# Will this change to a Trainium2 kernel pass its check?

The kernel runs 3 model parts in a row (loftr, wavlm, wan) on the 8 cores of one Trainium2 chip. It is written with Tile and Bass and kept as a source tree under src/, which a build step joins into one file. The check builds it, runs it in the instruction-level simulator with the race detector on, and compares the outputs with a reference. The source before the change passes.

## The change

~~~diff
--- a/src/common/arena.py
+++ b/src/common/arena.py
@@ -32,14 +32,24 @@
     top = max(e for _, e, _ in placed)
     assert top <= SBUF_BYTES, f"the plan needs {top} bytes of a partition"
     return {b.name: s for s, _, b in placed}, top
+class Live(dict):
+    def __init__(self, bufs):
+        super().__init__()
+        self.bufs, self.stage = bufs, "start"
+    def __getitem__(self, name):
+        b = self.bufs.get(name)
+        assert b is None or at(b.first) <= at(self.stage) <= at(b.last), f"{name} in {self.stage}: planned for {b.first} ... {b.last}"
+        return super().__getitem__(name)
 class Arena:
     def __init__(self, tc, pool, psum, bufs):
         self.tc, self.pool, self.banks = tc, pool, psum
         self.bufs = {b.name: b for b in bufs}
         assert len(self.bufs) == len(bufs), "two buffers of one name"
         self.offsets, self.top = place(bufs)
+        self.live = Live(self.bufs)
     def sbuf(self, name, rows=None):
         b = self.bufs[name]
+        assert at(b.first) <= at(self.live.stage) <= at(b.last), f"{name} taken in {self.live.stage}: planned for {b.first} ... {b.last}"
         shape = [rows or b.rows, *b.shape]
         return self.pool.tile(shape, b.dtype, name=name.replace(".", "_"), tag=name, bufs=b.bufs, offset=self.offsets[name])
     def psum(self, shape, dtype=F32, kind="one"):
--- a/src/common/halves.py
+++ b/src/common/halves.py
@@ -2,14 +2,14 @@
 from src.common.types import ALU, BF16
 ROWS = 64
 HALVES = ((0, slice(0, 64)), (1, slice(64, 128)))
-def project(k, ps, lhs, rhs, bias=None):
+def project(k, ps, lhs, rhs, bias=None, stop=True):
     pairs = [([x] * 2, [rhs(i, 0), rhs(i, 1)]) for i, x in enumerate(lhs)]
     if bias:
         pick, row = bias
         pairs.insert(0, ([pick] * 2, [row(0), row(1)]))
     for i, (left, right) in enumerate(pairs):
         for h, p in HALVES:
-            k.nc.tensor.matmul(ps[p, :], left[h], right[h], start=i == 0, stop=i == len(pairs) - 1)
+            k.nc.tensor.matmul(ps[p, :], left[h], right[h], start=i == 0 and bias is not None, stop=stop and i == len(pairs) - 1)
 def stats(k, chunks, eps, name):
     nc = k.nc
     raw = k.small(name + "_raw", [128, len(chunks), nc.vector.BN_STATS_DIM])
--- a/src/common/kernel.py
+++ b/src/common/kernel.py
@@ -11,7 +11,7 @@
         self.arena = Arena(tc, pool, psum, bufs)
         self.scratch = scratch
         self.sbuf, self.psum = self.arena.sbuf, self.arena.psum
-        self.live = {}
+        self.live = self.arena.live
         self.pids = {q: q.partition_id() for q in (self.nc.sync, self.nc.scalar)}
         self.pid = self.pids[self.nc.sync]
         self.exchange = Exchange(self, exchanges)
--- a/src/loftr/attention.py
+++ b/src/loftr/attention.py
@@ -1,4 +1,5 @@
 from src.common.types import ACT, ALU
+from src.common.warm import NS
 from src.loftr.config import FLOOR, PAIRS, TILES, TOKENS
 def by_tile(ap):
     lead = " ".join("abcd"[: len(ap.shape) - 1])
@@ -50,6 +51,7 @@
         a.scores(unit)
     for unit in range(3, 2 * TILES):
         a.scores(unit)
+        k.warm.fill(NS)
         a.values(unit - 3)
         if unit == TILES + 2:
             a.divide(0)
--- a/src/schedule.py
+++ b/src/schedule.py
@@ -48,26 +48,26 @@
     "loftr.kv": (qkv.keys_and_values,),
     "loftr.q": (
         opened("loftr.y"), load("loftr.w_mup", "loftr.w_mdown", "wavlm.w_q", "wavlm.w_k", "wavlm.w_v", "wavlm.w_o"),
-        batch("middle", "sync", wavlm_load.gains, wan_load.memory), qkv.queries, turn_vectors, rope.tables, fill(3),
+        batch("middle", "sync", wavlm_load.gains, wan_load.memory), qkv.queries, fill(6),
     ),
     "loftr.attn": (attention.attend,),
     "loftr.out": (mlp.out_projection,),
     "loftr.up": (tables(GELU), mlp.up),
-    "loftr.down": (mlp.down, tables(LOGS), opened("wavlm.mix"), fill(6)),
+    "loftr.down": (mlp.down, tables(LOGS), opened("wavlm.mix"), turn_vectors, rope.tables, fill(3)),
     "wavlm.qkv": (load("wavlm.w_up", "wavlm.w_down", "wan.w_mod", "wan.w_ck"), wavlm_qkv.qkv, wavlm_out.load_residual),
     "wavlm.attn": (wavlm_attention.attend, mlp.output, opened("wavlm.h2"), load("wan.w_cv"), memory.columns, fill(3)),
     "wavlm.out": (wavlm_out.out_projection,),
     "wavlm.gather": (
         wavlm_out.gather_rows, opened("wavlm.parts"), load("wan.w_q", "wan.w_k", "wan.w_v"), wavlm_out.residual_rows,
-        memory.keys, tables(GELU), fill(2),
+        memory.keys, tables(GELU), fill(1),
     ),
     "wavlm.mlp": (wavlm_mlp.mlp, close, opened("wan.x")),
     "wan.mod": (tables(EXPS), mod.modulation, tables(LOGS)),
-    "wan.memory": (memory.values,),
+    "wan.memory": (fill(2),),
     "wavlm.reduce": (wavlm_mlp.reduce,),
     "wavlm.end": (),
     "wan.x": (enter.enter, opened("wan.stats"), load("wan.w_o")),
-    "wan.values": (fill(6),),
+    "wan.values": (memory.values,),
     "wan.qk": (mod.gains, wan_qkv.inputs, wan_qkv.queries_keys, rope.send_stats, enter.residual),
     "wan.v": (
         memory.scale_keys, memory.send, enter.send_output, close, load("wan.w_cq"), opened("wan.mix"),
@@ -77,7 +77,7 @@
     "wan.attn": (wan_attention.attend, wavlm_mlp.output, opened("wan.h2"), load("wan.w_co", "wan.w_up")),
     "wan.gates": (mod.gates, fill(3)),
     "wan.out": (load("wan.w_down"), wan_out.out_projection),
-    "wan.queries": (cross.queries,),
+    "wan.queries": (cross.queries, wan_out.out_residual),
     "wan.cross": (cross.cross,),
     "wan.crossout": (wan_out.cross_out,),
     "wan.gather": (wan_out.gather_rows, opened("wan.parts"), tables(GELU), fill(4)),
@@ -95,6 +95,7 @@
     ):
         k = Kernel(tc, ins, outs, pool, psum, scratch, PLAN, LOADS, EXCHANGES)
         for stage in STAGES:
+            k.live.stage = stage
             with tc.nc.named_scope(stage):
                 for work in WORK[stage]:
                     work(k)
--- a/src/wan/attention.py
+++ b/src/wan/attention.py
@@ -3,10 +3,11 @@
 from src.common.pipeline import pipelined
 from src.common.softmax import Softmax
 from src.common.types import BF16
+from src.common.warm import NS
 class Attention:
     def __init__(self, k):
         self.k, self.mix, self.soft = k, k.sbuf("wan.mix"), Softmax(k, 1, "wan_soft")
-        self.ps, self.p, self.total, self.pT = {}, {}, {}, {}
+        self.ps, self.p, self.total, self.turned, self.pT = {}, {}, {}, {}, {}
     def scores(self, u):
         k, t, (h, i) = self.k, self.k.live, divmod(u, 4)
         self.ps[u] = ps = k.psum([128, 1, 512])
@@ -22,8 +23,12 @@
             k.nc.tensor.transpose(turned[:, key, :], p[:, 0, key * 128 : (key + 1) * 128], k.consts.ident)
         if i == 0:
             self.pT[h] = k.sbuf("wan.pT")
-        copy = k.nc.vector.tensor_copy if u % 2 else k.nc.scalar.copy
-        copy(self.pT[h][:, :, i * 128 : (i + 1) * 128], turned[:])
+        self.turned[u] = turned
+        k.warm.fill(2 * NS)
+    def copy(self, u):
+        h, i = divmod(u, 4)
+        copy = self.k.nc.scalar.copy if u % 3 else self.k.nc.vector.tensor_copy
+        copy(self.pT[h][:, :, i * 128 : (i + 1) * 128], self.turned.pop(u)[:])
     def values(self, u):
         k, (h, i) = self.k, divmod(u, 4)
         if i < 3:
@@ -33,7 +38,7 @@
         k.nc.scalar.copy(self.mix[:, :, h, :], ps[:].rearrange("p (s t) -> p s t", s=8))
 def attend(k):
     a = Attention(k)
-    pipelined(8, (0, a.scores), (1, a.exponents), (2, a.turn), (4, a.values))
+    pipelined(8, (0, a.scores), (1, a.exponents), (3, a.copy), (2, a.turn), (4, a.values))
     received = k.live["wan.mix_all"][:].rearrange("p (r h) t -> p r (h t)", h=2)
     k.exchange.send(0, SWAP_COLUMNS, a.mix[:].rearrange("p s h t -> p s (h t)"), received)
     k.exchange.close()
--- a/src/wan/cross.py
+++ b/src/wan/cross.py
@@ -3,27 +3,30 @@
 from src.common.norm import inverse_root
 from src.common.pipeline import pipelined
 from src.common.softmax import Softmax
-from src.common.types import ACT, ALU, BF16
+from src.common.types import ACT, ALU, AX
+from src.common.warm import NS
 from src.wan.config import D, EPS, SCALE, TILES
-from src.wan.out import column, project, slots
+from src.wan.out import Project, chunk, column, slots
 def queries(k):
     nc, t = k.nc, k.live
     x2T, cq, t["wan.cqT"] = k.sbuf("wan.x2T"), k.sbuf("wan.cq"), k.sbuf("wan.cqT")
-    for c, copy in enumerate((nc.vector.tensor_copy, nc.scalar.copy)):
-        copy(x2T[:, c, :, :], halves.turn(k, t["wan.x2b"][:, 384 * c : 384 * c + 384], 3)[:])
     sums, gain = k.small("wan_cq_sums", [128, 2]), k.small("wan_cq_gain", [128, TILES])
     nc.vector.tensor_tensor(gain[:], k.vectors["wan_g_cqn"], k.vectors["wan_g_ckn"], ALU.mult)
-    def emit(c, ps):
-        junk, at = k.sbuf("wan.junk"), slice(384 * c, 384 * c + 384)
-        nc.vector.tensor_copy(cq[:, at], ps[:])
-        nc.scalar.activation(junk[:], ps[:], ACT.Square, accum_out=sums[:, c : c + 1])
+    project = Project(k, "cq")
+    for step, copy in enumerate((nc.scalar.copy, nc.scalar.copy)):
+        copy(x2T[:, step, :, :], halves.turn(k, t["wan.x2b"][:, chunk(step)], 3)[:])
+        lhs = [(f, column(x2T, slot)) for slot, f in slots() if slot[0] == step]
+        for c in range(2):
+            ps = project.add(c, lhs, first=step == 0, last=step == 1)
+            if step:
+                nc.vector.tensor_copy(cq[:, chunk(c)], ps[:])
+                nc.scalar.activation(k.sbuf("wan.junk")[:], ps[:], ACT.Square, accum_out=sums[:, c : c + 1])
+    for c in range(2):
         out = halves.by_half(t["wan.cqT"][:, c, :, :])
-        nc.vector.tensor_tensor(out, halves.by_half(halves.turn(k, cq[:, at], 3)[:]), halves.spread(gain[:], 6, 3 * c, 3), ALU.mult)
-    project(k, "cq", [(f, column(x2T, slot)) for slot, f in slots()], emit)
+        nc.vector.tensor_tensor(out, halves.by_half(halves.turn(k, cq[:, chunk(c)], 3)[:]), halves.spread(gain[:], 6, 3 * c, 3), ALU.mult)
     scale, ps = k.small("wan_cq_scale", [128, 1]), k.psum([128, 2])
     nc.tensor.matmul(ps[:], k.consts.pair_mean, sums[:], start=True, stop=True)
-    nc.vector.tensor_copy(sums[:], ps[:])
-    nc.vector.tensor_tensor(scale[:], sums[:, 0:1], sums[:, 1:2], ALU.add)
+    nc.vector.reduce_sum(scale[:], ps[:], axis=AX.X)
     inverse_root(k, scale[:], scale[:], EPS, 2.0 / D)
     nc.vector.tensor_scalar_mul(scale[:], scale[:], SCALE)
     t["wan.cscale"] = scale
@@ -31,7 +34,7 @@
     def __init__(self, k):
         self.k, self.soft = k, Softmax(k, 1, "wan_csoft")
         self.keys = k.live["wan.ck_all"][:].rearrange("p r h m -> p (r h) m")
-        self.ps, self.p, self.total, self.pT, self.out = {}, {}, {}, {}, {}
+        self.ps, self.p, self.total, self.turned, self.pT, self.out = {}, {}, {}, {}, {}, {}
     def heads(self, u):
         c, j = divmod(u, 3)
         return [(h, p, 6 * h + 3 * c + j, (c, j, h)) for h, p in halves.HALVES]
@@ -45,8 +48,11 @@
     def turn(self, u):
         k, p = self.k, self.p.pop(u)
         self.soft.divide(p, self.total.pop(u))
-        self.pT[u] = k.sbuf("wan.cpT")
-        k.nc.vector.tensor_copy(self.pT[u][:], halves.turn(k, p[:, 0, :], 2)[:])
+        self.turned[u] = halves.turn(k, p[:, 0, :], 2)
+        k.warm.fill(NS)
+    def copy(self, u):
+        self.pT[u] = self.k.sbuf("wan.cpT")
+        self.k.nc.scalar.copy(self.pT[u][:], self.turned.pop(u)[:])
     def values(self, u):
         k, (c, j), pT = self.k, divmod(u, 3), self.pT.pop(u)
         if j == 0:
@@ -59,5 +65,5 @@
 def cross(k):
     k.live["wan.cmix"] = k.sbuf("wan.cmix")
     a = Cross(k)
-    pipelined(6, (0, a.scores), (1, a.exponents), (2, a.turn), (3, a.values))
+    pipelined(6, (0, a.scores), (1, a.exponents), (2, a.turn), (2, a.copy), (3, a.values))
 
--- a/src/wan/out.py
+++ b/src/wan/out.py
@@ -9,35 +9,47 @@
 def column(tile, slot):
     c, j, h = slot
     return tile[:, c, j, 64 * h : 64 * h + 64]
-def project(k, name, lhs, emit):
-    w, rows, row = k.live["wan.w_" + name], k.live["wan.rows"], ROW_BIASES.index("b_" + name)
-    for c in range(2):
-        at = [slice(HALF * h + 384 * c, HALF * h + 384 * c + 384) for h in range(2)]
-        ps, bias = k.psum([128, 384]), (row_pick(k, N_ROWS, row, TOKENS), lambda h: rows[0:N_ROWS, at[h]])
-        halves.project(k, ps, [x for _, x in lhs], lambda i, h: w[:, lhs[i][0], at[h]], bias)
-        emit(c, ps)
+class Project:
+    def __init__(self, k, name):
+        self.k, self.w, self.row = k, k.live["wan.w_" + name], ROW_BIASES.index("b_" + name)
+        self.ps = [k.psum([128, 384]), k.psum([128, 384])]
+    def add(self, c, lhs, first=True, last=True):
+        k, at = self.k, [slice(HALF * h + 384 * c, HALF * h + 384 * c + 384) for h in range(2)]
+        rows = k.live["wan.rows"]
+        bias = (row_pick(k, N_ROWS, self.row, TOKENS), lambda h: rows[0:N_ROWS, at[h]]) if first else None
+        halves.project(k, self.ps[c], [x for _, x in lhs], lambda i, h: self.w[:, lhs[i][0], at[h]], bias, stop=last)
+        return self.ps[c]
+def chunk(c):
+    return slice(384 * c, 384 * c + 384)
 def out_projection(k):
     nc, t = k.nc, k.live
     t["wan.x2"], t["wan.x2b"] = x2, x2b = k.sbuf("wan.x2"), k.sbuf("wan.x2b")
-    def emit(c, ps):
-        at = slice(384 * c, 384 * c + 384)
+    project, lhs = Project(k, "o"), [(f, t["wan.mix_all"][:, f, :]) for f in range(TILES)]
+    for c in range(2):
+        at, ps = chunk(c), project.add(c, lhs)
         nc.vector.tensor_tensor(x2[:, at], ps[:], t["wan.gate2"][:, at], ALU.mult)
-        nc.vector.tensor_tensor(x2[:, at], x2[:, at], t["wan.res"][:, at], ALU.add)
-        nc.scalar.copy(x2b[:, at], x2[:, at])
-    project(k, "o", [(f, t["wan.mix_all"][:, f, :]) for f in range(TILES)], emit)
+        nc.vector.tensor_tensor(x2b[:, at], x2[:, at], t["wan.res"][:, at], ALU.add)
+def out_residual(k):
+    for c in range(2):
+        x2 = k.live["wan.x2"][:, chunk(c)]
+        k.nc.vector.tensor_tensor(x2, x2, k.live["wan.res"][:, chunk(c)], ALU.add)
 def cross_out(k):
     nc, t = k.nc, k.live
     t["wan.x3"], t["wan.x3n"] = x3, x3n = k.sbuf("wan.x3"), k.sbuf("wan.x3n")
-    at = [slice(0, 384), slice(384, 768)]
-    lhs = [(f, column(t["wan.cmix"], slot)) for slot, f in slots()]
-    project(k, "co", lhs, lambda c, ps: nc.vector.tensor_tensor(x3[:, at[c]], ps[:], t["wan.x2"][:, at[c]], ALU.add))
-    mean, rstd = halves.stats(k, [x3[:, a] for a in at], EPS, "wan_ln2")
-    for a in at:
-        normalize(k, x3n[:, a], x3[:, a], mean, rstd)
+    project = Project(k, "co")
+    for step in range(2):
+        lhs = [(f, column(t["wan.cmix"], slot)) for slot, f in slots() if slot[0] == step]
+        for c in range(2):
+            ps = project.add(c, lhs, first=step == 0, last=step == 1)
+            if step:
+                nc.vector.tensor_tensor(x3[:, chunk(c)], ps[:], t["wan.x2"][:, chunk(c)], ALU.add)
+    mean, rstd = halves.stats(k, [x3[:, chunk(c)] for c in range(2)], EPS, "wan_ln2")
+    for c in range(2):
+        normalize(k, x3n[:, chunk(c)], x3[:, chunk(c)], mean, rstd)
 def gather_rows(k):
     nc, t, h2 = k.nc, k.live, k.sbuf("wan.h2")
     for c in range(2):
-        ps, tmp = halves.turn(k, t["wan.x3n"][:, 384 * c : 384 * c + 384], 3), k.sbuf("wan.h2t")
+        ps, tmp = halves.turn(k, t["wan.x3n"][:, chunk(c)], 3), k.sbuf("wan.h2t")
         out = halves.by_half(h2[:, c, :].rearrange("p (j c) -> p j c", j=3))
         gain, bias = t["wan.gain4"][:], t["wan.mod"][:, 36:48]
         nc.vector.tensor_tensor(tmp[:], halves.by_half(ps[:]), halves.spread(gain, 6, 3 * c, 3), ALU.mult)
--- a/src/wan/plan.py
+++ b/src/wan/plan.py
@@ -4,10 +4,10 @@
 WEIGHTS = [
     Buf("wan.w_mod", (TILES, 1152), BF16, "loftr.attn", "wan.mod"),
     Buf("wan.w_ck", (TILES, 256), BF16, "loftr.down", "wavlm.gather"),
-    Buf("wan.w_cv", (TILES, 256), BF16, "loftr.down", "wan.memory"),
+    Buf("wan.w_cv", (TILES, 256), BF16, "loftr.down", "wan.values"),
     Buf("wan.w_q", (TILES, 256), BF16, "wavlm.qkv", "wan.qk"),
     Buf("wan.w_k", (TILES, 256), BF16, "wavlm.qkv", "wan.qk"),
-    Buf("wan.w_v", (TILES, 256), BF16, "wavlm.qkv", "wan.v"),
+    Buf("wan.w_v", (TILES, 256), BF16, "wavlm.qkv", "wan.rope"),
     Buf("wan.w_o", (TILES, D), BF16, "wavlm.mlp", "wan.out"),
     Buf("wan.w_cq", (TILES, D), BF16, "wan.qk", "wan.queries"),
     Buf("wan.w_co", (TILES, D), BF16, "wan.attn", "wan.crossout"),
@@ -16,9 +16,9 @@
 ]
 EARLY = [
     Buf("wan.rows", (D,), BF16, "start", "wan.reduce"),
-    Buf("wan.cos_in", (4, 64), BF16, "start", "loftr.q"),
-    Buf("wan.sin_in", (4, 64), BF16, "start", "loftr.q"),
-    Buf("wan.twice", (4, 64, 2), BF16, "start", "loftr.q", bufs=2),
+    Buf("wan.cos_in", (4, 64), BF16, "start", "loftr.down"),
+    Buf("wan.sin_in", (4, 64), BF16, "start", "loftr.down"),
+    Buf("wan.twice", (4, 64, 2), BF16, "start", "loftr.down", bufs=2),
     Buf("wan.cosT", (512,), BF16, "loftr.q", "wan.rope"),
     Buf("wan.sinT", (512,), BF16, "loftr.q", "wan.rope"),
     Buf("wan.mem", (2, D), BF16, "loftr.q", "wavlm.attn"),
@@ -34,22 +34,22 @@
     Buf("wan.cstat", (MEMORY,), F32, "wavlm.gather", "wan.x"),
     Buf("wan.cstat_all", (MEMORY,), F32, "wavlm.mlp", "wan.v"),
     Buf("wan.crk", (MEMORY,), F32, "wan.v", "wan.v"),
-    Buf("wan.ck_all", (8, 2, MEMORY), BF16, "wan.qk", "wan.cross"),
-    Buf("wan.cv_all", (8, 2, 256), BF16, "wan.qk", "wan.cross"),
+    Buf("wan.ck_all", (8, 2, MEMORY), BF16, "wan.x", "wan.cross"),
+    Buf("wan.cv_all", (8, 2, 256), BF16, "wan.x", "wan.cross"),
 ]
 SELF = [
     Buf("wan.xn", (384,), BF16, "wan.x", "wan.x"),
     Buf("wan.x", (3, 128), BF16, "wan.x", "wan.x"),
     Buf("wan.xT", (8, 6 * TOKENS), BF16, "wavlm.mlp", "wan.qk"),
-    Buf("wan.hT", (TILES, 512), BF16, "wan.qk", "wan.v"),
+    Buf("wan.hT", (TILES, 512), BF16, "wan.qk", "wan.rope"),
     Buf("wan.sq", (2, 512), BF16, "wan.qk", "wan.qk", bufs=2),
     Buf("wan.qg", (2, 512), BF16, "wan.qk", "wan.v"),
     Buf("wan.kg", (2, 512), BF16, "wan.qk", "wan.v"),
     Buf("wan.v", (4, 256), BF16, "wan.v", "wan.attn"),
     Buf("wan.stat_q", (4,), F32, "wan.qk", "wan.v"),
     Buf("wan.stat_k", (512,), F32, "wan.qk", "wan.v"),
-    Buf("wan.stat_q_all", (8, 4), F32, "wan.qk", "wan.rope"),
-    Buf("wan.stat_k_all", (512,), F32, "wan.qk", "wan.rope"),
+    Buf("wan.stat_q_all", (8, 4), F32, "wan.x", "wan.rope"),
+    Buf("wan.stat_k_all", (512,), F32, "wan.x", "wan.rope"),
     Buf("wan.rk", (512,), F32, "wan.rope", "wan.rope"),
     Buf("wan.rq", (4,), F32, "wan.rope", "wan.attn"),
     Buf("wan.t1", (512,), BF16, "wan.v", "wan.v", bufs=2),
@@ -59,10 +59,10 @@
     Buf("wan.p", (1, 512), BF16, "wan.attn", "wan.attn", bufs=3),
     Buf("wan.pT", (4, 512), BF16, "wan.attn", "wan.attn", bufs=2),
     Buf("wan.mix", (8, 2, TOKENS), BF16, "wan.attn", "wan.out"),
-    Buf("wan.mix_all", (16, TOKENS), BF16, "wan.attn", "wan.out"),
+    Buf("wan.mix_all", (16, TOKENS), BF16, "wan.v", "wan.out"),
 ]
 CROSS = [
-    Buf("wan.res", (HALF,), BF16, "wan.v", "wan.out"),
+    Buf("wan.res", (HALF,), BF16, "wan.qk", "wan.queries"),
     Buf("wan.x2", (HALF,), F32, "wan.out", "wan.crossout"),
     Buf("wan.x2b", (HALF,), BF16, "wan.out", "wan.queries"),
     Buf("wan.x2T", (2, 3, 128), BF16, "wan.queries", "wan.queries"),
@@ -76,12 +76,12 @@
     Buf("wan.x3n", (HALF,), BF16, "wan.crossout", "wan.gather"),
     Buf("wan.h2t", (3, 2, TOKENS), BF16, "wan.gather", "wan.gather", bufs=2),
     Buf("wan.h2", (2, 6 * TOKENS), BF16, "wan.gather", "wan.up"),
-    Buf("wan.h2a", (8, 6 * TOKENS), BF16, "wan.out", "wan.up"),
-    Buf("wan.h2b", (8, 6 * TOKENS), BF16, "wan.out", "wan.up"),
+    Buf("wan.h2a", (8, 6 * TOKENS), BF16, "wan.attn", "wan.up"),
+    Buf("wan.h2b", (8, 6 * TOKENS), BF16, "wan.attn", "wan.up"),
     Buf("wan.hid", (HTILES, 512), BF16, "wan.up", "wan.down"),
     Buf("wan.part", (4, D), BF16, "wan.down", "wan.reduce"),
-    Buf("wan.parts_a", (2, D), BF16, "wan.up", "wan.reduce"),
-    Buf("wan.parts_b", (2, D), BF16, "wan.up", "wan.reduce"),
+    Buf("wan.parts_a", (2, D), BF16, "wan.gather", "wan.reduce"),
+    Buf("wan.parts_b", (2, D), BF16, "wan.gather", "wan.reduce"),
     Buf("wan.last", (384,), F32, "wan.reduce", "wan.reduce", bufs=2),
     Buf("wan.y", (2, 384), BF16, "wan.reduce", "wan.end"),
     Buf("wan.y_all", (4, D), BF16, "wan.down", "wan.end"),
--- a/src/wavlm/attention.py
+++ b/src/wavlm/attention.py
@@ -2,10 +2,11 @@
 from src.common.pipeline import pipelined
 from src.common.softmax import Softmax
 from src.common.types import BF16
+from src.common.warm import NS
 class Attention:
     def __init__(self, k):
         self.k, self.mix, self.soft = k, k.sbuf("wavlm.mix"), Softmax(k, 2, "wavlm_soft")
-        self.ps, self.p, self.total, self.pT = {}, {}, {}, {}
+        self.ps, self.p, self.total, self.turned, self.pT = {}, {}, {}, {}, {}
     def scores(self, u):
         k, t, (b, i) = self.k, self.k.live, divmod(u, 2)
         self.ps[u] = ps = k.psum([128, 2, 2, 128])
@@ -25,7 +26,11 @@
                 k.nc.tensor.transpose(turned[:, key, head, :], p[:, head, key * 128 : (key + 1) * 128], k.consts.ident)
         if i == 0:
             self.pT[b] = k.sbuf("wavlm.pT")
-        k.nc.scalar.copy(self.pT[b][:, :, :, i, :], turned[:])
+        self.turned[u] = turned
+        k.warm.fill(NS)
+    def copy(self, u):
+        b, i = divmod(u, 2)
+        self.k.nc.scalar.copy(self.pT[b][:, :, :, i, :], self.turned.pop(u)[:])
     def values(self, u):
         k, (b, i) = self.k, divmod(u, 2)
         if i == 0:
@@ -38,7 +43,7 @@
             k.nc.vector.tensor_copy(out, ps[p, head, :].rearrange("p (i m) -> p i m", i=2))
 def attend(k):
     a = Attention(k)
-    pipelined(4, (0, a.scores), (1, a.exponents), (2, a.turn), (3, a.values))
+    pipelined(4, (0, a.scores), (1, a.exponents), (2, a.turn), (2, a.copy), (3, a.values))
     k.exchange.send(0, SWAP_COLUMNS, a.mix[:])
     k.exchange.close()
 
--- a/src/wavlm/plan.py
+++ b/src/wavlm/plan.py
@@ -31,7 +31,7 @@
     Buf("wavlm.part", (4, D), BF16, "wavlm.mlp", "wavlm.reduce"),
     Buf("wavlm.parts", (4, D), BF16, "wavlm.gather", "wavlm.reduce"),
     Buf("wavlm.z2", (HALF,), F32, "wavlm.reduce", "wavlm.end"),
-    Buf("wavlm.y", (HALF,), BF16, "wavlm.end", "wan.v"),
+    Buf("wavlm.y", (HALF,), BF16, "wavlm.reduce", "wan.v"),
     Buf("wavlm.y_all", (4, D), BF16, "wan.x", "wan.attn"),
 ]
 EXCHANGES = {
~~~

## Review

The change makes halves.project start a PSUM accumulation just when a bias is given, and it splits wan.out.Project over steps. Which files and lines of src/ call halves.project, Project, project or define them?

~~~text
$ grep -rnE 'project\(|Project|import.*project' src
src/wan/cross.py:8:from src.wan.out import column, project, slots
src/wan/cross.py:22:    project(k, "cq", [(f, column(x2T, slot)) for slot, f in slots()], emit)
src/wan/mlp.py:38:        halves.project(k, ps, [k.consts.fold_block(b) for b in range(4)], lambda b, h: parts[b][:, at[h]], bias)
src/wan/out.py:12:def project(k, name, lhs, emit):
src/wan/out.py:17:        halves.project(k, ps, [x for _, x in lhs], lambda i, h: w[:, lhs[i][0], at[h]], bias)
src/wan/out.py:27:    project(k, "o", [(f, t["wan.mix_all"][:, f, :]) for f in range(TILES)], emit)
src/wan/out.py:33:    project(k, "co", lhs, lambda c, ps: nc.vector.tensor_tensor(x3[:, at[c]], ps[:], t["wan.x2"][:, at[c]], ALU.add))
src/wavlm/mlp.py:30:    halves.project(k, ps, [k.consts.fold_block(b) for b in range(4)], lambda b, h: parts[:, b, HALF * h : HALF * (h + 1)], bias)
src/wavlm/out.py:17:    halves.project(k, ps, [mix[:, i, :] for i in range(6)], lambda i, h: w[:, i, HALF * h : HALF * (h + 1)], bias)
src/common/halves.py:5:def project(k, ps, lhs, rhs, bias=None):
src/loftr/mlp.py:7:def project(k, name, lhs, kt, add, out, lo):
src/loftr/mlp.py:17:        project(k, "o", t["loftr.mixT"], 6, t["loftr.x"], x2, lo)
src/loftr/mlp.py:39:        project(k, "mdown", t["loftr.hid"], 12, t["loftr.x2"], y, lo)
~~~

The callers of halves.project are wan/mlp.py line 38, wavlm/mlp.py line 30, wavlm/out.py line 17 and wan/out.py line 17; each printed one passes a bias argument. The changed arena adds the Live class and a stage check that can refuse the build. What do src/common/arena.py's place, sbuf and psum do with stages, offsets and banks?

~~~text
$ cat -n src/common/arena.py | sed -n '1,60p'
1	from dataclasses import dataclass
2	from src.common.stages import at
3	from src.common.types import BF16, F32, PART
4	SBUF_BYTES = 208_000
5	BANK = 2048
6	@dataclass(frozen=True)
7	class Buf:
8	    name: str
9	    shape: tuple
10	    dtype: object
11	    first: str
12	    last: str
13	    bufs: int = 1
14	    rows: int = PART
15	    @property
16	    def bytes(self):
17	        n = 4 if self.dtype == F32 else 2
18	        for d in self.shape:
19	            n *= d
20	        return -(-n // 32) * 32
21	    def meets(self, other):
22	        return at(self.first) <= at(other.last) and at(other.first) <= at(self.last)
23	def place(bufs):
24	    placed = []
25	    for b in sorted(bufs, key=lambda b: (-b.bytes * b.bufs, b.name)):
26	        size, low = b.bytes * b.bufs, 0
27	        for start, end, _ in sorted((s, e, o.name) for s, e, o in placed if b.meets(o)):
28	            if start - low >= size:
29	                break
30	            low = max(low, end)
31	        placed.append((low, low + size, b))
32	    top = max(e for _, e, _ in placed)
33	    assert top <= SBUF_BYTES, f"the plan needs {top} bytes of a partition"
34	    return {b.name: s for s, _, b in placed}, top
35	class Arena:
36	    def __init__(self, tc, pool, psum, bufs):
37	        self.tc, self.pool, self.banks = tc, pool, psum
38	        self.bufs = {b.name: b for b in bufs}
39	        assert len(self.bufs) == len(bufs), "two buffers of one name"
40	        self.offsets, self.top = place(bufs)
41	    def sbuf(self, name, rows=None):
42	        b = self.bufs[name]
43	        shape = [rows or b.rows, *b.shape]
44	        return self.pool.tile(shape, b.dtype, name=name.replace(".", "_"), tag=name, bufs=b.bufs, offset=self.offsets[name])
45	    def psum(self, shape, dtype=F32, kind="one"):
46	        return self.banks.tile(shape, dtype, name="ps_" + kind, tag=kind, **KINDS[kind])
47	KINDS = {"one": dict(offset=0, bufs=7), "warm": dict(offset=7 * BANK, bufs=1)}
~~~

psum gives seven rotating banks of 2048 bytes plus one warm bank. The stage asserts depend on the order of STAGES. Which work does each stage of src/schedule.py hold, and which helper opens exchanges?

~~~text
$ cat -n src/schedule.py | sed -n '1,80p'
1	from concourse import mybir
2	from src.common import consts, vectors, warm
3	from src.common.kernel import Kernel
4	from src.common.stages import STAGES
5	from src.loftr import attention, load as loftr_load, mlp, plan as loftr_plan, qkv
6	from src.wan import attention as wan_attention, cross, enter, load as wan_load, memory, mlp as wan_mlp, mod
7	from src.wan import out as wan_out, plan as wan_plan, qkv as wan_qkv, rope
8	from src.wavlm import attention as wavlm_attention, load as wavlm_load, mlp as wavlm_mlp, out as wavlm_out
9	from src.wavlm import plan as wavlm_plan, qkv as wavlm_qkv
10	PLAN = [*consts.BUFS, *warm.BUFS, *vectors.BUFS, *loftr_plan.BUFS, *wavlm_plan.BUFS, *wan_plan.BUFS]
11	LOADS = [*loftr_load.LOADS, *wavlm_load.LOADS, *wan_load.LOADS]
12	EXCHANGES = {**loftr_plan.EXCHANGES, **wavlm_plan.EXCHANGES, **wan_plan.EXCHANGES}
13	ORDERED = {getattr(mybir.EngineType, e) for e in ("SP", "PE", "DVE", "Activation")}
14	def load(*names):
15	    return lambda k: k.stream.issue(*names)
16	def opened(name):
17	    return lambda k: k.exchange.open(name)
18	def fill(us):
19	    return lambda k: k.warm.fill(int(us * 1000))
20	def tables(set_name):
21	    return lambda k: k.nc.scalar.preload_act_table_set(set_name)
22	LOGS, EXPS, GELU = "natural_log_exp_and_others", "exp_and_others", "gelu_apprx_tanh_and_others"
23	def batch(name, queue, *adders):
24	    def issue(k):
25	        b = k.batch(getattr(k.nc, queue), name)
26	        for add in adders:
27	            add(k, b)
28	        b.issue()
29	    return issue
30	def close(k):
31	    k.exchange.close()
32	def ident(k, b):
33	    k.consts.add_first(b)
34	def other_tables(k, b):
35	    k.consts.add_later(b)
36	def vectors_of(bank):
37	    return lambda k, b: k.vectors.add(bank, b)
38	def turn_vectors(k):
39	    k.vectors.turn("later")
40	WORK = {
41	    "start": (
42	        batch("rows", "sync", loftr_load.rows), batch("first", "scalar", ident, vectors_of("first"), loftr_load.small), tables(LOGS),
43	        load("loftr.w_k", "loftr.w_v", "loftr.w_q", "loftr.w_o"),
44	        batch("later", "sync", other_tables, wavlm_load.small, wavlm_load.positions, vectors_of("later"), wan_load.small),
45	        opened("loftr.kv"), fill(8),
46	    ),
47	    "loftr.norm": (qkv.norm,),
48	    "loftr.kv": (qkv.keys_and_values,),
49	    "loftr.q": (
50	        opened("loftr.y"), load("loftr.w_mup", "loftr.w_mdown", "wavlm.w_q", "wavlm.w_k", "wavlm.w_v", "wavlm.w_o"),
51	        batch("middle", "sync", wavlm_load.gains, wan_load.memory), qkv.queries, turn_vectors, rope.tables, fill(3),
52	    ),
53	    "loftr.attn": (attention.attend,),
54	    "loftr.out": (mlp.out_projection,),
55	    "loftr.up": (tables(GELU), mlp.up),
56	    "loftr.down": (mlp.down, tables(LOGS), opened("wavlm.mix"), fill(6)),
57	    "wavlm.qkv": (load("wavlm.w_up", "wavlm.w_down", "wan.w_mod", "wan.w_ck"), wavlm_qkv.qkv, wavlm_out.load_residual),
58	    "wavlm.attn": (wavlm_attention.attend, mlp.output, opened("wavlm.h2"), load("wan.w_cv"), memory.columns, fill(3)),
59	    "wavlm.out": (wavlm_out.out_projection,),
60	    "wavlm.gather": (
61	        wavlm_out.gather_rows, opened("wavlm.parts"), load("wan.w_q", "wan.w_k", "wan.w_v"), wavlm_out.residual_rows,
62	        memory.keys, tables(GELU), fill(2),
63	    ),
64	    "wavlm.mlp": (wavlm_mlp.mlp, close, opened("wan.x")),
65	    "wan.mod": (tables(EXPS), mod.modulation, tables(LOGS)),
66	    "wan.memory": (memory.values,),
67	    "wavlm.reduce": (wavlm_mlp.reduce,),
68	    "wavlm.end": (),
69	    "wan.x": (enter.enter, opened("wan.stats"), load("wan.w_o")),
70	    "wan.values": (fill(6),),
71	    "wan.qk": (mod.gains, wan_qkv.inputs, wan_qkv.queries_keys, rope.send_stats, enter.residual),
72	    "wan.v": (
73	        memory.scale_keys, memory.send, enter.send_output, close, load("wan.w_cq"), opened("wan.mix"),
74	        lambda k: rope.turn(k, "k"), lambda k: rope.turn(k, "q"), lambda k: wan_qkv.values(k, (0, 1)),
75	    ),
76	    "wan.rope": (rope.apply_rms, lambda k: wan_qkv.values(k, (2, 3))),
77	    "wan.attn": (wan_attention.attend, wavlm_mlp.output, opened("wan.h2"), load("wan.w_co", "wan.w_up")),
78	    "wan.gates": (mod.gates, fill(3)),
79	    "wan.out": (load("wan.w_down"), wan_out.out_projection),
80	    "wan.queries": (cross.queries,),
~~~

The plan moves first and last stages of several buffers. In which order does src/common/stages.py list the stages, and does at return a plain index?

~~~text
$ cat -n src/common/stages.py | sed -n '1,60p'
1	STAGES = (
2	    "start", "loftr.norm", "loftr.kv", "loftr.q", "loftr.attn", "loftr.out", "loftr.up", "loftr.down",
3	    "wavlm.qkv", "wavlm.attn", "wavlm.out", "wavlm.gather", "wavlm.mlp", "wan.mod", "wan.memory",
4	    "wavlm.reduce", "wavlm.end", "wan.x", "wan.values", "wan.qk", "wan.v", "wan.rope", "wan.attn", "wan.gates",
5	    "wan.out", "wan.queries", "wan.cross", "wan.crossout", "wan.gather", "wan.up", "wan.down", "wan.reduce", "wan.end",
6	)
7	def at(stage):
8	    return STAGES.index(stage)
~~~

The stage order is one plain index, and the opened lists match the moved first stages so far: wan.stats in wan.x, wan.mix in wan.v, wan.h2 in wan.attn. What do the remaining stages of src/schedule.py and the kernel start hold?

~~~text
$ cat -n src/schedule.py | sed -n '80,125p'
80	    "wan.queries": (cross.queries,),
81	    "wan.cross": (cross.cross,),
82	    "wan.crossout": (wan_out.cross_out,),
83	    "wan.gather": (wan_out.gather_rows, opened("wan.parts"), tables(GELU), fill(4)),
84	    "wan.up": (wan_mlp.up,),
85	    "wan.down": (wan_mlp.down, opened("wan.y"), fill(4)),
86	    "wan.reduce": (wan_mlp.reduce,),
87	    "wan.end": (wan_mlp.output,),
88	}
89	def run(tc, ins, outs):
90	    with (
91	        tc.sbuf_pool(name="arena", bufs=1) as pool,
92	        tc.sbuf_pool(name="scratch", bufs=2) as scratch,
93	        tc.psum_pool(name="banks", bufs=1) as psum,
94	        tc.manual_schedule(engines=ORDERED),
95	    ):
96	        k = Kernel(tc, ins, outs, pool, psum, scratch, PLAN, LOADS, EXCHANGES)
97	        for stage in STAGES:
98	            with tc.nc.named_scope(stage):
99	                for work in WORK[stage]:
100	                    work(k)
~~~

turn_vectors and rope.tables move from loftr.q to loftr.down, behind opened wavlm.mix. turn_vectors turns the later bank of k.vectors. Which stages do the buffers of src/common/vectors.py span?

~~~text
$ cat -n src/common/vectors.py | sed -n '1,60p'
1	from src.common.arena import Buf
2	from src.common.types import BF16, F32
3	from src.loftr.config import COLUMN_VECTORS as LOFTR
4	from src.wan.config import COLUMN_VECTORS as WAN
5	from src.wavlm.config import COLUMN_VECTORS as WAVLM
6	BANKS = {"first": LOFTR, "later": WAVLM + WAN}
7	SIZES = {name: sum(e[1] for e in entries) for name, entries in BANKS.items()}
8	BUFS = [
9	    Buf("vec.rows_first", (128,), BF16, "start", "start"),
10	    Buf("vec.rows_later", (128,), BF16, "start", "loftr.q"),
11	    Buf("vec.cols_first", (SIZES["first"],), F32, "start", "loftr.up"),
12	    Buf("vec.cols_later", (SIZES["later"],), F32, "start", "wan.end"),
13	]
14	class Vectors:
15	    def __init__(self, k):
16	        self.k, self.at, self.banks = k, {}, {}
17	    def add(self, bank, batch):
18	        k = self.k
19	        self.banks[bank] = rows, cols = k.sbuf("vec.rows_" + bank), k.sbuf("vec.cols_" + bank)
20	        k.nc.vector.memset(rows[:], 0.0)
21	        at = 0
22	        for name, n, width, own in BANKS[bank]:
23	            src = k.ins[name]
24	            if len(src.shape) == 2:
25	                src = src.rearrange("o c -> (o c)")
26	            src = src.rearrange("(r p) -> r p", p=width)
27	            if own:
28	                src = src[own(k.pids[batch.queue], n), :]
29	            batch.add(rows, rows[at : at + n, 0:width], src)
30	            self.at[name] = (cols, at, n)
31	            at += n
32	    def turn(self, bank):
33	        nc, (rows, cols) = self.k.nc, self.banks.pop(bank)
34	        ps = self.k.psum([128, 128], BF16)
35	        nc.tensor.transpose(ps[:], rows[:], self.k.consts.ident)
36	        nc.vector.tensor_copy(cols[:], ps[:, 0 : SIZES[bank]])
37	    def __getitem__(self, name):
38	        cols, at, n = self.at[name]
39	        return cols[:, at : at + n]
~~~

vec.rows_later ends at loftr.q, the change leaves it so, and Vectors.turn reads it through self.banks in loftr.down, past the Live assert. The hazards are that overlap, the PSUM rotation and the start flag. To place vec.rows_later, the buffers that share its stages are needed. Which shapes and stages does src/loftr/plan.py give?

~~~text
$ cat -n src/loftr/plan.py | sed -n '1,60p'
1	from src.common.arena import Buf
2	from src.common.types import BF16, F32
3	from src.loftr.config import D, HIDDEN, PAIRS, TILES, TOKENS
4	BUFS = [
5	    Buf("loftr.w_q", (6, D), BF16, "start", "loftr.q"),
6	    Buf("loftr.w_k", (6, D), BF16, "start", "loftr.kv"),
7	    Buf("loftr.w_v", (6, D), BF16, "start", "loftr.kv"),
8	    Buf("loftr.w_o", (6, D), BF16, "start", "loftr.out"),
9	    Buf("loftr.w_mup", (6, HIDDEN), BF16, "start", "loftr.up"),
10	    Buf("loftr.w_mdown", (12, D), BF16, "start", "loftr.down"),
11	    Buf("loftr.rows", (D,), BF16, "start", "loftr.down"),
12	    Buf("loftr.causal", (16,), BF16, "start", "loftr.attn"),
13	    Buf("loftr.x", (D,), BF16, "start", "loftr.out", rows=TOKENS),
14	    Buf("loftr.xn", (D,), BF16, "loftr.norm", "loftr.norm", rows=TOKENS),
15	    Buf("loftr.hT", (6, TOKENS), BF16, "loftr.norm", "loftr.q"),
16	    Buf("loftr.z", (6, TOKENS), F32, "loftr.kv", "loftr.q", bufs=2),
17	    Buf("loftr.e", (6, TOKENS), F32, "loftr.kv", "loftr.q", bufs=2),
18	    Buf("loftr.qp", (PAIRS, 2, TOKENS), BF16, "start", "loftr.attn"),
19	    Buf("loftr.kT", (PAIRS * TOKENS,), BF16, "loftr.kv", "loftr.q"),
20	    Buf("loftr.v", (D,), BF16, "loftr.kv", "loftr.q", rows=TOKENS),
21	    Buf("loftr.kT_in", (8, PAIRS * TOKENS), BF16, "start", "loftr.attn"),
22	    Buf("loftr.v_all", (TILES, D), BF16, "start", "loftr.attn"),
23	    Buf("loftr.s", (TILES, 2, 3, 2, TOKENS), BF16, "loftr.attn", "loftr.attn"),
24	    Buf("loftr.root", (3, 2, TOKENS), F32, "loftr.attn", "loftr.attn", bufs=2),
25	    Buf("loftr.mixT", (PAIRS, TOKENS), BF16, "loftr.attn", "loftr.out"),
26	    Buf("loftr.x2", (D,), F32, "loftr.out", "loftr.down", rows=TOKENS),
27	    Buf("loftr.x2n", (D,), BF16, "loftr.out", "loftr.up", rows=TOKENS),
28	    Buf("loftr.h2T", (6, TOKENS), BF16, "loftr.up", "loftr.up"),
29	    Buf("loftr.zh", (6, TOKENS), F32, "loftr.up", "loftr.up", bufs=2),
30	    Buf("loftr.hid", (12, TOKENS), BF16, "loftr.up", "loftr.down"),
31	    Buf("loftr.y", (D,), BF16, "loftr.down", "wavlm.attn", rows=TOKENS),
32	    Buf("loftr.yT", (6, 64), BF16, "loftr.down", "wavlm.qkv"),
33	    Buf("loftr.y_all", (TILES, D), BF16, "loftr.q", "wavlm.attn"),
34	]
35	EXCHANGES = {"loftr.kv": ("loftr.kT_in", "loftr.v_all"), "loftr.y": ("wavlm.hT", "loftr.y_all")}
~~~

The placement needs the sizes behind the names. Which constants do the config files of src/ define?

~~~text
$ grep -rnE '^[A-Z_, ]+ = |^    Buf\("(const|ident|c\.)|Buf\("[a-z]+\.?[a-z0-9_]*", \([^)]*\), [A-Z0-9]+, "start", "wan.end"' src
src/wan/config.py:2:D, HALF = 1536, 768
src/wan/config.py:3:TILES = 12
src/wan/config.py:4:HEADS = 12
src/wan/config.py:5:TOKENS = 64
src/wan/config.py:6:MEMORY = 256
src/wan/config.py:7:HIDDEN, HTILE, HTILES = 560, 112, 5
src/wan/config.py:8:EPS = 1e-6
src/wan/config.py:9:SCALE = 0.088388348
src/wan/config.py:10:ALL = ("core_a", "core_b", "hbm")
src/wan/config.py:11:COLUMN_VECTORS = (
src/wan/config.py:18:ROW_BIASES = ("b_o", "b_cq", "b_co", "b_down")
src/wan/config.py:19:OWN_BIASES = ("b_v", "b_cv")
src/wan/config.py:20:N_ROWS = 6
src/wan/config.py:21:SHARDS = {
src/wan/plan.py:4:WEIGHTS = [
src/wan/plan.py:17:EARLY = [
src/wan/plan.py:40:SELF = [
src/wan/plan.py:64:CROSS = [
src/wan/plan.py:89:BUFS = [*WEIGHTS, *EARLY, *SELF, *CROSS]
src/wan/plan.py:90:EXCHANGES = {
src/wan/load.py:4:LOADS = [
src/wan/qkv.py:17:ORDER = [6 * copy + 3 * h + j for j in range(3) for h in range(2) for copy in range(2)]
src/wavlm/config.py:2:D, HALF = 768, 384
src/wavlm/config.py:3:HEAD = 64
src/wavlm/config.py:4:TOKENS = 64
src/wavlm/config.py:5:HIDDEN = 384
src/wavlm/config.py:6:EPS = 1e-5
src/wavlm/config.py:7:SCALE = 0.125
src/wavlm/config.py:8:ALL = ("core_a", "core_b", "hbm")
src/wavlm/config.py:9:COLUMN_VECTORS = (
src/wavlm/config.py:13:ROW_BIASES = ("b_o", "b_down")
src/wavlm/config.py:14:ROW_GAINS = ("g_a", "b_a", "g_m", "b_m")
src/wavlm/config.py:15:SHARDS = {
src/wavlm/plan.py:4:BUFS = [
src/wavlm/plan.py:37:EXCHANGES = {
src/wavlm/load.py:6:LOADS = [Load(f"wavlm.w_{name}", own=128) for name in "qkv"] + [Load("wavlm.w_o"), Load("wavlm.w_up", gate="loftr.y"), Load("wavlm.w_down")]
src/schedule.py:10:PLAN = [*consts.BUFS, *warm.BUFS, *vectors.BUFS, *loftr_plan.BUFS, *wavlm_plan.BUFS, *wan_plan.BUFS]
src/schedule.py:11:LOADS = [*loftr_load.LOADS, *wavlm_load.LOADS, *wan_load.LOADS]
src/schedule.py:12:EXCHANGES = {**loftr_plan.EXCHANGES, **wavlm_plan.EXCHANGES, **wan_plan.EXCHANGES}
src/schedule.py:13:ORDERED = {getattr(mybir.EngineType, e) for e in ("SP", "PE", "DVE", "Activation")}
(95 lines in all)
~~~

loftr/plan.py shows the buffers around loftr.q. What are D, HIDDEN, PAIRS, TILES, TOKENS and the column vectors in src/loftr/config.py?

~~~text
$ cat -n src/loftr/config.py | sed -n '1,40p'
1	D = 768
2	HEADS, HEAD = 12, 64
3	PAIRS = 6
4	TILES = 5
5	TOKENS = 80
6	HIDDEN = 1536
7	EPS = 1e-5
8	FLOOR = 1e-6
9	COLUMN_VECTORS = (
10	    ("loftr_g_a", 6, 128, None), ("loftr_b_a", 6, 128, None), ("loftr_b_q", 6, 128, None), ("loftr_b_k", 6, 128, None),
11	    ("loftr_g_m", 6, 128, None), ("loftr_b_m", 6, 128, None), ("loftr_b_mup", 12, 128, None),
12	)
13	ROW_BIASES = ("loftr_b_v", "loftr_b_o", "loftr_b_mdown")
14	SHARDS = {}
~~~

The behaviour of a tile read after another tile took its bytes lies in the library. Which lines of docs speak of explicit offsets of pool tiles and their overlap or release?

~~~text
$ grep -rnE 'offset=.*tile|explicit offset|`offset`|offset.*(slot|tag)|(stale|freed|released).*tile|tile.*(stale|freed|released)' docs
(library or docs, not printed)
~~~

The docs grep pointed to docs/trainium-docs/programming-models/02-tile.md lines 48 to 61 on tiles placed by hand: their bytes may overlap and first writes wait on earlier tiles. What happens on a read of an older tile after a newer tile has written its bytes?

~~~text
$ cat -n docs/trainium-docs/programming-models/02-tile.md | sed -n '44,68p'
(library or docs, not printed)
~~~

02-tile.md line 48 says that a tile's first write waits for the last use of tiles written earlier on its bytes. vec.rows_later lands at bytes 73728 to 73984, inside loftr.s, 64512 to 74112. Who writes and reads loftr.s in src/loftr/attention.py, and on which engines?

~~~text
$ cat -n src/loftr/attention.py | sed -n '1,70p'
1	from src.common.types import ACT, ALU
2	from src.loftr.config import FLOOR, PAIRS, TILES, TOKENS
3	def by_tile(ap):
4	    lead = " ".join("abcd"[: len(ap.shape) - 1])
5	    return ap.rearrange(f"{lead} (j t) -> {lead} j t", t=TILES)
6	def flat(ap):
7	    return ap.rearrange("p n h (j t) -> p (n h j) t", t=TILES)
8	class Attention:
9	    def __init__(self, k):
10	        self.k, self.s, self.sums = k, k.sbuf("loftr.s"), {}
11	        self.keys = k.live["loftr.kT_in"][:].rearrange("p r i -> p (r i)")
12	    def scores(self, unit):
13	        k, (half, i) = self.k, divmod(unit, TILES)
14	        nc, mask, qp = k.nc, k.live["loftr.causal"], k.live["loftr.qp"]
15	        ps = k.psum([128, 3, 2, 16, TILES - i])
16	        for n in range(3):
17	            pair = 3 * half + n
18	            nc.tensor.matmul(ps[:, n, :, :, :], self.keys[:, pair * TILES + i :: PAIRS * TILES], by_tile(qp[:, pair, :, :])[:, :, :, i:], start=True, stop=True)
19	        out = by_tile(self.s[:, i, half, :, :, :])
20	        diag_out, diag = (x[:, :, :, :, c].rearrange("p n h j -> p (n h) j") for x, c in ((out, i), (ps, 0)))
21	        nc.vector.tensor_tensor(diag_out, diag, mask[:].unsqueeze(1).to_broadcast([128, 6, 16]), ALU.mult)
22	        if i < TILES - 1:
23	            rest_out, rest = (x.rearrange("p n h j t -> p (n h j) t") for x in (out[:, :, :, :, i + 1 :], ps[:, :, :, :, 1:]))
24	            nc.scalar.copy(rest_out, rest)
25	    def values(self, unit):
26	        k, (half, i) = self.k, divmod(unit, TILES)
27	        nc, v_all = k.nc, k.live["loftr.v_all"]
28	        if i == 0:
29	            self.sums[half] = k.psum([128, 3, 2, TOKENS]), k.psum([128, 3, 2, TOKENS])
30	        mix, total = self.sums[half]
31	        flags = dict(stop=i == TILES - 1, skip_group_check=True)
32	        for n in range(3):
33	            pair = 3 * half + n
34	            rhs = by_tile(self.s[:, i, half, n, :, :])[:, :, :, i:]
35	            nc.tensor.matmul(by_tile(mix[:, n, :, :])[:, :, :, i:], v_all[:, i, pair * 128 : (pair + 1) * 128], rhs, start=i + n == 0, **flags)
36	        out, rhs = flat(total[:])[:, :, i:], flat(self.s[:, i, half, :, :, :])[:, :, i:]
37	        nc.tensor.matmul(out, k.consts.ones, rhs, start=i == 0, **flags)
38	    def divide(self, half):
39	        k, (mix, total) = self.k, self.sums[half]
40	        root, mixT = k.sbuf("loftr.root"), k.live["loftr.mixT"]
41	        k.nc.scalar.activation(root[:], total[:], ACT.Ln, bias=k.consts.value(FLOOR))
42	        k.nc.scalar.activation(root[:], root[:], ACT.Exp, scale=-1.0)
43	        for head, p in ((0, slice(0, 64)), (1, slice(64, 128))):
44	            out = mixT[p, 3 * half : 3 * half + 3, :]
45	            k.nc.vector.tensor_tensor(out, mix[p, :, head, :], root[p, :, head, :], ALU.mult)
46	def attend(k):
47	    k.live["loftr.mixT"] = k.sbuf("loftr.mixT")
48	    a = Attention(k)
49	    for unit in range(3):
50	        a.scores(unit)
51	    for unit in range(3, 2 * TILES):
52	        a.scores(unit)
53	        a.values(unit - 3)
54	        if unit == TILES + 2:
55	            a.divide(0)
56	    for unit in range(2 * TILES - 3, 2 * TILES):
57	        a.values(unit)
58	    a.divide(1)
~~~

Unit 9 of loftr attention writes loftr.s on nc.vector, line 21, and values reads it on nc.tensor, lines 35 and 37. Byte 73728 is 9216 into loftr.s; the half 1, tile 4 block spans 4*1920+960=8640 to 9600. Does the build refuse this cycle with vec.rows_later?

## Verdict

1. The change moves turn_vectors from loftr.q to loftr.down. Buffers wan.cos_in, wan.sin_in and wan.twice are extended, but vec.rows_later stays start to loftr.q (vectors.py line 10). Vectors.turn takes it from self.banks, so the Live assert does not see it.
2. place, worked with the printed sizes: for start to loftr.q, 0-27648 holds loftr.w_k, w_q and w_v, then w_mdown to 46080 and w_mup to 64512, loftr.e to 68352, loftr.z to 72192, loftr.v to 73728; loftr.w_o starts at 74112. vec.rows_later takes 73728-73984. loftr.s, loftr.attn alone, takes 64512-74112 after wan.w_mod, w_mdown and w_mup.
3. Before, the transpose of vec.rows_later preceded attention, so the wait of loftr.s was met. Now the first write of loftr.s, that of unit 0 on nc.vector (attention.py line 21), must wait for the transpose in loftr.down (02-tile.md line 48). values reads loftr.s on nc.tensor ahead of that transpose, and PE and DVE keep program order (schedule.py lines 13 and 94). This closes a cycle.
4. Lesser hazards: the printed callers of halves.project pass a bias, so start holds; the opened lists match the moved first stages for wan.stats, wan.mix and wan.h2. PSUM rotation with delayed copies and the shared-bank accumulation were not fully worked and stay open, at lower weight.
5. The build likely reports the deadlock.

Forecast: deadlock.

## The check

~~~text
tile_stack_loftr_wavlm_wan.py: 44 modules, 1581 lines
E   concourse.bass_interp.DeadlockException: Deadlock detected!
E   Tile loftr_s_482 (needed by I-487, InstTensorTensor from src/loftr/attention.py:22) is waiting for a slot of tag 'loftr.s' of pool 'arena' (bufs=1); live tiles on the bytes of that tag's free slots: vec_rows_later_178.
E   If tiles on the same bytes must be live at the same time, give one of them other bytes, for example with offset= or a larger ring window.
Core 0 deadlocked waiting for tile slot loftr_s_482 (space=SB, bytes=1228800, tag=Some("loftr.s_arena_95")) in I-487
(cores stuck: [0]; every core's waits and its program are in check.log)
1 failed
~~~

## Finding the cause

The build refused the kernel with the forecast cycle: loftr.s waits on vec_rows_later_178, and no tile beyond that pair is named. Vectors.turn still reads vec.rows_later in loftr.down. Does the build order all tiles once the plan holds that buffer through loftr.down, and do the outputs match?

The build names loftr_s_482 at I-487, the InstTensorTensor in src/loftr/attention.py line 22, waiting for bytes on which vec_rows_later_178 is live. The change moved turn_vectors from loftr.q to loftr.down in src/schedule.py, so the transpose of vec.rows_later in src/common/vectors.py line 35 comes after loftr attention. Line 10 of that file still ends the buffer at loftr.q, so place puts it on 73728-73984, inside loftr.s at 64512-74112. The first write of loftr.s waits for the transpose, while the matmuls that read loftr.s stand ahead of that transpose on the tensor engine, which keeps program order. The new Live assert does not catch it, because turn takes the tile from self.banks.

~~~diff
--- a/src/common/vectors.py
+++ b/src/common/vectors.py
@@ -7,7 +7,7 @@
 SIZES = {name: sum(e[1] for e in entries) for name, entries in BANKS.items()}
 BUFS = [
     Buf("vec.rows_first", (128,), BF16, "start", "start"),
-    Buf("vec.rows_later", (128,), BF16, "start", "loftr.q"),
+    Buf("vec.rows_later", (128,), BF16, "start", "loftr.down"),
     Buf("vec.cols_first", (SIZES["first"],), F32, "start", "loftr.up"),
     Buf("vec.cols_later", (SIZES["later"],), F32, "start", "wan.end"),
 ]
~~~

With vec.rows_later planned through loftr.down, place keeps it apart from loftr.s and every buffer up to that stage, so the cycle should be gone. The kernel likely builds and likely passes; the PSUM rotation of the delayed copies is the part that was not fully worked.

~~~text
tile_stack_loftr_wavlm_wan.py: 44 modules, 1581 lines
Relative error of output 0 in the simulator: 3.023e-03
Relative error of output 1 in the simulator: 8.205e-03
Relative error of output 2 in the simulator: 7.841e-03
1 passed
~~~

## Why

The change moves turn_vectors from loftr.q to loftr.down in src/schedule.py, while src/common/vectors.py still plans vec.rows_later from start to loftr.q, and loftr.s lies over its bytes. By 02-tile.md, the first write of a tile placed with offset= is held until earlier-written tiles sharing those bytes are used for the last time; here that use is the transpose in Vectors.turn, written on nc.tensor after the matmuls that read loftr.s. The build reported a deadlock: loftr_s_482, needed by I-487, waited on bytes where vec_rows_later_178 was live. Changing just the last stage of vec.rows_later to loftr.down made the check pass, which bears out the overlap; the part of the order on nc.tensor was not isolated. In these versions the check passed when vec.rows_later was planned through the stage of its transpose, and failed when its plan ended earlier.

Read before the verdict: src/common/arena.py:1-60, src/schedule.py:1-80, src/common/stages.py:1-60, src/schedule.py:80-125, src/common/vectors.py:1-60, src/loftr/plan.py:1-60, src/loftr/config.py:1-40, docs/trainium-docs/programming-models/02-tile.md:44-68, src/loftr/attention.py:1-70.
